# Will this change to a Trainium2 kernel pass its check?

The kernel runs 3 model parts in a row (mamba780, stable3, mt5d) on the 8 cores of one Trainium2 chip. It is written with Tile and Bass and kept as a source tree under src/, which a build step joins into one file. The check builds it, runs it in the instruction-level simulator with the race detector on, and compares the outputs with a reference. The source before the change passes.

## The change

~~~diff
--- a/src/common/exchange.py
+++ b/src/common/exchange.py
@@ -9,10 +9,8 @@
     def send(self, mine):
         cc = self.handle
         cc.remote_dma_broadcast_einops(self.every, mine, remote_sem=cc.sems[0], repeat="R p f -> S p R f")
-        trigger = cc.last_trigger
         cc.wait_inc(cc.sems[0], ARRIVALS, acquire=[self.every])
         self.block.__exit__(None, None, None)
-        return trigger
 def gather(k, every, mine):
-    return Gather(k, every).send(mine)
+    Gather(k, every).send(mine)
 
--- a/src/common/stream.py
+++ b/src/common/stream.py
@@ -4,8 +4,8 @@
     def __init__(self, k, lists):
         self.k, self.waiting = k, [load for loads in lists for load in loads]
         self.held = None
-    def hold(self, trigger):
-        self.held = trigger
+    def hold(self, arrived):
+        self.held = arrived
     def reach(self, stage):
         order, rows = self.k.arena.order, self.k.arena.rows
         later = []
@@ -14,7 +14,7 @@
                 piece = PIECE if name.startswith("s_") else None
                 load = self.k.nc.sync.dma_start(out=self.k[name][index], in_=source, max_dma_last_dim=piece)
                 if self.held is not None:
-                    follow(self.k, load, self.held, "bulk load after a send")
+                    follow(self.k, load, self.held, "bulk load after a gather")
                     self.held = None
             else:
                 later.append((name, index, source))
--- a/src/mamba780/outproj.py
+++ b/src/mamba780/outproj.py
@@ -7,11 +7,12 @@
     return exchange.Gather(k, k["m_all"][:].bitcast(F32))
 def project(k, gather):
     nc, every = k.nc, k["m_all"]
-    k.stream.hold(gather.send(k["m_pack"][:].bitcast(F32)))
+    gather.send(k["m_pack"][:].bitcast(F32))
     nc.scalar.preload_act_table_set("natural_log_exp_and_others")
     pe.warm(k, 1, k["m_pack"][:, :CH], WARM)
     total = k["m_rms"][:]
-    nc.vector.tensor_reduce(out=total, in_=every[:].bitcast(F32)[:, :, CH // 2], axis=AX.X, op=ALU.add)
+    arrived = nc.vector.tensor_reduce(out=total, in_=every[:].bitcast(F32)[:, :, CH // 2], axis=AX.X, op=ALU.add)
+    k.stream.hold(arrived)
     inverse_root(k, total, total, 1.0 / INNER, EPS)
     ps = k.bank(0, (P, OUT), F32, "m_ps_out")
     pe.chain(k, ps[:], [(every[:, r, c * T : (c + 1) * T], k["m_wo"][:, r * CC + c, :]) for r in range(8) for c in range(CC)])
@@ -21,7 +22,6 @@
     for n, (a, b) in enumerate(PARTS):
         nc.vector.bn_stats(out=stat[:, 6 * n : 6 * n + 6], in_=out[:, a:b])
 def hand_over(k, every):
-    send = exchange.gather(k, every[:].bitcast(F32), k["m_out"][:].bitcast(F32))
-    k.stream.hold(send)
-    k.nc.sync.dma_start(out=k.outs[0][:, :].rearrange("p (r n) -> p r n", r=8), in_=every[:, :, :OUT])
+    exchange.gather(k, every[:].bitcast(F32), k["m_out"][:].bitcast(F32))
+    k.nc.gpsimd.dma_start(out=k.outs[0][:, :].rearrange("p (r n) -> p r n", r=8), in_=every[:, :, :OUT])
 
--- a/src/mamba780/plan.py
+++ b/src/mamba780/plan.py
@@ -3,10 +3,10 @@
 ROWS = [
     ("m_x", (P, D), BF16, "boot", "mamba_norm"),
     ("m_xs", (P, OUT), BF16, "boot", "mamba_out"),
-    ("m_small", (1, 3 * HEADS), BF16, "boot", "mamba_norm"),
+    ("m_small", (1, 3 * HEADS), BF16, "boot", "mamba_in"),
     ("m_ga", (P, KC), BF16, "boot", "mamba_norm"),
-    ("m_go", (CC, P), BF16, "boot", "mamba_norm"),
-    ("m_taps", (TAPS, UC * P), BF16, "boot", "mamba_norm"),
+    ("m_go", (CC, P), BF16, "boot", "mamba_in"),
+    ("m_taps", (TAPS, UC * P), BF16, "boot", "mamba_in"),
     ("m_wdt", (P, KC, HEADS), BF16, "boot", "mamba_in"),
     ("m_wu", (P, KC, UC * P), BF16, "boot", "mamba_in"),
     ("m_wz", (P, KC, CH), BF16, "boot", "mamba_in"),
@@ -17,9 +17,9 @@
     ("m_ht", (P, KC, T), BF16, "mamba_norm", "mamba_in"),
     ("m_vec", (P, 3 * HEADS), F32, "mamba_norm", "mamba_decay"),
     ("m_gcol", (P, CC), F32, "mamba_norm", "mamba_mix"),
-    ("m_tcol", (P, UC, TAPS), BF16, "mamba_norm", "mamba_norm"),
+    ("m_tcol", (P, UC, TAPS), BF16, "mamba_norm", "mamba_in"),
     ("m_diag", (P, UC, TAPS, P), BF16, "mamba_norm", "mamba_conv"),
-    ("m_scol", (P, CC), F32, "mamba_norm", "mamba_norm"),
+    ("m_scol", (P, CC), F32, "mamba_norm", "mamba_in"),
     ("m_sdiag", (P, CC, P), BF16, "mamba_norm", "mamba_mix"),
     ("m_ut", (P, UC, T + 4), BF16, "boot", "mamba_conv"),
     ("m_gate", (P, CC, T), F32, "mamba_in", "mamba_mix"),
--- a/src/schedule.py
+++ b/src/schedule.py
@@ -18,10 +18,10 @@
     pe.warm(k, 7, k["ones"][:], 36)
     gather = mamba_out.open_gather(k)
     k.enter("mamba_norm")
-    mamba_norm.vectors(k)
     mamba_norm.norm(k)
     k.enter("mamba_in")
     dt = inproj.steps(k)
+    mamba_norm.vectors(k)
     k.enter("mamba_decay")
     decay.step_sizes(k, dt)
     decay.fades(k)
@@ -39,8 +39,8 @@
     mamba_out.hand_over(k, k["s_y0"])
 def stable(k):
     stable_norm.vectors(k)
+    stable_norm.norm(k)
     k.enter("stable_norm")
-    stable_norm.norm(k)
     stable_norm.plain_row(k)
     k.enter("stable_qkv")
     qkv.residual(k)
--- a/src/stable3/config.py
+++ b/src/stable3/config.py
@@ -12,7 +12,7 @@
 EPS = 1e-6
 GROUP = 8
 OCTETS = 16
-FOLD = (1, 2)
+RUN = 10
 HALF = 64
 VALUES = OCTETS * GROUP * E + 64
 SHARDS = {
--- a/src/stable3/norm.py
+++ b/src/stable3/norm.py
@@ -19,7 +19,7 @@
     nc, stat, mean = k.nc, k["s_stat"], k["s_mean"]
     sent = k["s_y0"][:].bitcast(F32)[:, :, OUT // 2 :].rearrange("p r (n s) -> p r n s", n=2)
     parts = stat[:, :16].rearrange("p (r n) s -> p r n s", n=2)
-    nc.vector.tensor_copy(parts, sent)
+    k.stream.hold(nc.vector.tensor_copy(parts, sent))
     nc.vector.tensor_copy(stat[:, 16:], stat[:, :11])
     nc.vector.bn_aggr(out=mean[:, :2], in_=stat[:])
     inverse_root(k, mean[:, 2:3], mean[:, 1:2], 1.0, EPS)
--- a/src/stable3/outproj.py
+++ b/src/stable3/outproj.py
@@ -12,5 +12,5 @@
     exchange.gather(k, k["s_every"][:], k["s_out"][:])
 def store(k):
     every = k["s_every"]
-    k.nc.sync.dma_start(out=k.outs[1][:, :], in_=every[:].rearrange("p r n -> p (r n)"))
+    k.nc.gpsimd.dma_start(out=k.outs[1][:, :], in_=every[:].rearrange("p r n -> p (r n)"))
 
--- a/src/stable3/plan.py
+++ b/src/stable3/plan.py
@@ -1,6 +1,6 @@
 from src.common.base import BF16, F32, P, at
 from src.mamba780.config import SLOT
-from src.stable3.config import B, CH, D, E, FOLD, GROUP, HALF, HEADS, KC, OCTETS, S, TILES, TURN, VALUES, WIDE
+from src.stable3.config import B, CH, D, E, GROUP, HALF, HEADS, KC, OCTETS, S, TILES, TURN, VALUES, WIDE
 ROWS = [
     ("s_y0", (P, 8, SLOT), BF16, "mamba_hand", "stable_norm"),
     ("s_x2", (P, D), BF16, "stable_norm", "stable_qkv"),
@@ -8,16 +8,16 @@
     ("s_turn", (1, 2 * TURN), BF16, "boot", "stable_norm"),
     ("s_wq", (P, KC, CH), BF16, "boot", "stable_pairs"),
     ("s_wk", (P, KC, CH), BF16, "mamba_hand", "stable_t0"),
-    ("s_wv", (P, KC, CH), BF16, "mamba_hand", "stable_t0"),
+    ("s_wv", (P, KC, CH), BF16, "stable_norm", "stable_t0"),
     *((f"s_k{t}{a}", (P, HALF, E), BF16, "stable_norm", f"stable_t{t}") for t in range(TILES) for a in range(2)),
     *((f"s_v{t}", (P, VALUES), BF16, "stable_norm" if t < 2 else "stable_t1", f"stable_t{t}") for t in range(TILES)),
     ("s_wo", (E, 32, CH), BF16, "stable_t1", "stable_out"),
     ("s_gb", (P, 2, KC), F32, "mamba_norm", "stable_norm"),
     ("s_cs", (P, 2, 2 * TURN), F32, "mamba_norm", "stable_t0"),
-    ("s_stat", (P, 27, 6), F32, "stable_norm", "stable_norm"),
-    ("s_mean", (P, 4), F32, "stable_norm", "stable_norm"),
-    ("s_xn", (P, WIDE), BF16, "stable_norm", "stable_norm"),
-    ("s_ht", (P, KC, B), BF16, "stable_norm", "stable_t0"),
+    ("s_stat", (P, 27, 6), F32, "mamba_hand", "stable_norm"),
+    ("s_mean", (P, 4), F32, "mamba_hand", "stable_norm"),
+    ("s_xn", (P, WIDE), BF16, "mamba_hand", "stable_norm"),
+    ("s_ht", (P, KC, B), BF16, "mamba_hand", "stable_t0"),
     ("s_qkv", (B, 3, CH), BF16, "stable_pairs", "stable_t0"),
     ("s_res", (B, CH), BF16, "stable_qkv", "stable_out"),
     ("s_rot", (P, 2, TILES, 2 * TURN), F32, "stable_pairs", "stable_t0"),
@@ -26,7 +26,7 @@
     ("s_vn", (P, TILES, E), F32, "stable_t0", "stable_t2"),
     ("s_new", (P, TILES), F32, "stable_t0", "stable_t2"),
     *((f"s_prod{a}", (P, HALF, E), BF16, "stable_pairs", "stable_t2") for a in range(2)),
-    *((f"s_flat{a}", (P, E // FOLD[a], HALF), BF16, "stable_t0", "stable_t2") for a in range(2)),
+    ("s_s", (P, TILES, S), F32, "stable_t0", "stable_t2"),
     ("s_soft", (P, TILES, 8), F32, "stable_t0", "stable_t2"),
     ("s_p", (P, TILES, S), BF16, "stable_t0", "stable_t2"),
     *((f"s_{n}{a}", (P, GROUP, P), BF16, "stable_t0", "stable_t2") for n in ("pm", "pt") for a in range(2)),
--- a/src/stable3/qkv.py
+++ b/src/stable3/qkv.py
@@ -5,11 +5,11 @@
     pid = k.pid("sync")
     k.nc.sync.dma_start(out=k["s_res"][:], in_=k["s_x2"][FIRST : FIRST + B, ds(pid * CH, CH)])
 def project(k, n):
-    ps = k.bank(n, (B, CH), F32, "s_ps_qkv")
+    ps = k.bank(n + 1, (B, CH), F32, "s_ps_qkv")
     pe.chain(k, ps[:], [(k["s_ht"][:, c, :], k["s_w" + "qkv"[n]][:, c, :]) for c in range(KC)])
     k.nc.scalar.copy(k["s_qkv"][:, n, :], ps[:])
 def pairs(k, first, count):
-    ps = k.bank(3, (P, TILES, 512), F32, "s_ps_pair")
+    ps = k.bank(4, (P, TILES, 512), F32, "s_ps_pair")
     row = ps[:, :, : count * E].rearrange("p t (n e) -> p t n e", e=E)
     for t in range(TILES):
         pe.chain(k, row[:, t], [(k["pick"][:, t, h, :], k["s_qkv"][:, first : first + count, h * E : (h + 1) * E]) for h in range(HEADS)])
--- a/src/stable3/scores.py
+++ b/src/stable3/scores.py
@@ -1,23 +1,24 @@
 from src.common import pe
 from src.common.base import ALU, AX, F32, FN, P, spread
-from src.stable3.config import E, FOLD, HALF, S, SCALE
+from src.stable3.config import E, HALF, RUN, SCALE
 def scores(k, t):
     nc = k.nc
-    ps = k.bank(6, (P, S), F32, "s_ps_s")
     q = spread(k["s_q"][:, t, :], 1, HALF)
     for a in range(2):
-        prod, flat = k[f"s_prod{a}"], k[f"s_flat{a}"]
+        prod = k[f"s_prod{a}"]
         nc.vector.tensor_tensor(out=prod[:], in0=k[f"s_k{t}{a}"][:], in1=q, op=ALU.mult)
-        n = E
-        for _ in range(FOLD[a] - 1):
-            n //= 2
-            nc.vector.tensor_tensor(out=prod[:, :, :n], in0=prod[:, :, :n], in1=prod[:, :, n : 2 * n], op=ALU.add)
-        nc.scalar.copy(flat[:].rearrange("p e s -> p s e"), prod[:, :, :n])
-        pe.chain(k, ps[:, a * HALF : (a + 1) * HALF], [(k["ident"][:], flat[:, e, :]) for e in range(n)], first=a == 0)
-    return ps
+        ps = k.bank(2 * a, (P, 2, 512), F32, "s_ps_s")
+        part = HALF // 2
+        for g in range(2):
+            rows = prod[:, g * part : (g + 1) * part]
+            out = ps[:, g, : part * RUN].rearrange("p (s e) -> p s e", e=RUN)
+            pe.chain(k, out, [(k["ident"][:], rows[:, :, e : e + RUN]) for e in range(0, E, RUN)])
+        sums = k["s_s"][:, t, a * HALF : (a + 1) * HALF].rearrange("p (g s) -> p g s", g=2)
+        nc.vector.tensor_reduce(out=sums, in_=ps[:, :, : part * RUN].rearrange("p g (s e) -> p g s e", e=RUN), axis=AX.X, op=ALU.add)
+    return k["s_s"][:, t, :]
 def softmax(k, t, s):
     nc, soft = k.nc, k["s_soft"][:, t]
-    s, new = s[:], k["s_new"][:, t : t + 1]
+    new = k["s_new"][:, t : t + 1]
     top, shift, total, fresh = (soft[:, n : n + 1] for n in range(4))
     nc.vector.tensor_reduce(out=top, in_=s, axis=AX.X, op=ALU.max)
     nc.vector.tensor_scalar(out=shift, in0=top, scalar1=new, scalar2=-SCALE, op0=ALU.max, op1=ALU.mult)
--- a/src/stable3/values.py
+++ b/src/stable3/values.py
@@ -10,7 +10,7 @@
     out = pm[:].rearrange("m i (g p) -> m i g p", g=GROUP)
     nc.vector.tensor_scalar(out=k["s_p"][:, t, :], in0=k["s_p"][:, t, :], scalar1=inverse, scalar2=None, op0=ALU.mult)
     nc.vector.tensor_tensor(out=out, in0=spread(p, 2, GROUP), in1=mask, op=ALU.mult)
-    ps = k.bank(t % 2, (P, GROUP, P), BF16, "s_ps_pt")
+    ps = k.bank(4 + t % 2, (P, GROUP, P), BF16, "s_ps_pt")
     for i in range(GROUP):
         pe.flip(k, ps[:, i, :], pm[:, i, :])
     nc.scalar.copy(k[f"s_pt{t % 2}"][:], ps[:])
~~~

## Review

The diff moves stage bounds in two plan files, reorders norm and vectors, and changes hold, scores and banks. Which files make up src, so that the arena, bank and stream code can be found?

~~~text
$ wc -l src/*
    1 src/NAME
  206 src/build.py
   49 src/common/arena.py
   22 src/common/base.py
   27 src/common/consts.py
   17 src/common/exchange.py
   16 src/common/kernel.py
    7 src/common/norms.py
    4 src/common/order.py
   12 src/common/pe.py
   21 src/common/stream.py
   27 src/main.py
   22 src/mamba780/config.py
    9 src/mamba780/conv.py
   25 src/mamba780/decay.py
   21 src/mamba780/inproj.py
   29 src/mamba780/mix.py
   34 src/mamba780/norm.py
   26 src/mamba780/outproj.py
   59 src/mamba780/plan.py
   30 src/mt5d/attention.py
   17 src/mt5d/config.py
   25 src/mt5d/cross.py
   23 src/mt5d/ffn.py
   25 src/mt5d/memory.py
   14 src/mt5d/norm.py
   57 src/mt5d/plan.py
   32 src/mt5d/selfattn.py
   73 src/schedule.py
   25 src/stable3/config.py
   47 src/stable3/norm.py
   15 src/stable3/outproj.py
   57 src/stable3/plan.py
   38 src/stable3/qkv.py
   27 src/stable3/scores.py
   31 src/stable3/values.py
 1170 total
~~~

The listing names 36 files, with memory placement likely in src/common/arena.py and stage order in src/schedule.py. How does the arena place rows, check stages, and hand out banks?

~~~text
$ cat -n src/common/arena.py | sed -n '1,49p'
1	from src.common.base import P, WORD
2	SBUF_BYTES = 212_800
3	ALIGN = 64
4	BANK = 2048
5	BANKS = 8
6	def width(shape, dtype):
7	    n = WORD[dtype]
8	    for s in shape[1:]:
9	        n *= s
10	    return n
11	class Arena:
12	    def __init__(self, tc, stages, rows):
13	        self.tc, self.order = tc, {s: i for i, s in enumerate(stages)}
14	        self.rows = {r[0]: r for r in rows}
15	        assert len(self.rows) == len(rows), "a tile name is used twice"
16	        self.offset = self._place(rows)
17	        self.tiles, self.counts = {}, {}
18	    def _life(self, row):
19	        a, b = self.order[row[3]], self.order[row[4]]
20	        assert a <= b, row
21	        return a, b
22	    def _place(self, rows):
23	        offset, placed = {}, []
24	        for row in sorted(rows, key=lambda r: (-width(r[1], r[2]), self._life(r)[0])):
25	            size = -(-width(row[1], row[2]) // ALIGN) * ALIGN
26	            a, b = self._life(row)
27	            taken = sorted((o, o + s) for o, s, c, d in placed if a <= d and c <= b)
28	            at = 0
29	            for lo, hi in taken:
30	                if at + size <= lo:
31	                    break
32	                at = max(at, hi)
33	            assert at + size <= SBUF_BYTES, f"no room for {row[0]}: {at + size} bytes"
34	            offset[row[0]] = at
35	            placed.append((at, size, a, b))
36	        self.used = max(o + s for o, s, _, _ in placed)
37	        return offset
38	    def open(self, stack):
39	        self.sbuf = stack.enter_context(self.tc.sbuf_pool(name="arena", bufs=1))
40	        self.psum = stack.enter_context(self.tc.psum_pool(name="banks", bufs=1))
41	    def __getitem__(self, name):
42	        if name not in self.tiles:
43	            _, shape, dtype, _, _ = self.rows[name]
44	            self.tiles[name] = self.sbuf.tile(list(shape), dtype, name=name, offset=self.offset[name])
45	        return self.tiles[name]
46	    def bank(self, first, shape, dtype, name):
47	        n = self.counts[name] = self.counts.get(name, 0) + 1
48	        assert first * BANK + width(shape, dtype) <= BANKS * BANK and shape[0] <= P
49	        return self.psum.tile(list(shape), dtype, name=f"{name}_{n}", offset=first * BANK)
~~~

The listing gives src/schedule.py 73 lines and the diff moves two calls in it. In what order are the stages entered, and what runs inside each one?

~~~text
$ cat -n src/schedule.py | sed -n '1,73p'
1	from src.common import pe
2	from src.common.base import F32, P
3	from src.mamba780 import conv, decay, inproj
4	from src.mamba780 import mix as mamba_mix
5	from src.mamba780 import norm as mamba_norm
6	from src.mamba780 import outproj as mamba_out
7	from src.mt5d import cross, ffn, memory, selfattn
8	from src.stable3 import norm as stable_norm
9	from src.stable3 import outproj as stable_out
10	from src.stable3 import qkv, scores, values
11	from src.stable3.config import B, HEADS, TILES
12	STAGES = [
13	    "boot", "mamba_norm", "mamba_in", "mamba_decay", "mamba_conv", "mamba_mix", "mamba_out", "mamba_hand",
14	    "stable_norm", "stable_qkv", "stable_pairs", "stable_t0", "stable_t1", "stable_t2", "stable_out",
15	    "mt5_self", "mt5_cross", "mt5_ffn", "end",
16	]
17	def mamba(k):
18	    pe.warm(k, 7, k["ones"][:], 36)
19	    gather = mamba_out.open_gather(k)
20	    k.enter("mamba_norm")
21	    mamba_norm.vectors(k)
22	    mamba_norm.norm(k)
23	    k.enter("mamba_in")
24	    dt = inproj.steps(k)
25	    k.enter("mamba_decay")
26	    decay.step_sizes(k, dt)
27	    decay.fades(k)
28	    inproj.channels(k)
29	    inproj.gate(k)
30	    k.enter("mamba_conv")
31	    conv.conv(k)
32	    k.enter("mamba_mix")
33	    mamba_mix.links(k)
34	    mamba_mix.values(k)
35	    mamba_mix.mix(k)
36	    k.enter("mamba_out")
37	    mamba_out.project(k, gather)
38	    k.enter("mamba_hand")
39	    mamba_out.hand_over(k, k["s_y0"])
40	def stable(k):
41	    stable_norm.vectors(k)
42	    k.enter("stable_norm")
43	    stable_norm.norm(k)
44	    stable_norm.plain_row(k)
45	    k.enter("stable_qkv")
46	    qkv.residual(k)
47	    k.enter("stable_pairs")
48	    qkv.query(k)
49	    mix = k.bank(7, (P, HEADS * B), F32, "s_ps_mix")
50	    for t in range(TILES):
51	        k.enter(f"stable_t{t}")
52	        values.clear_pads(k, t)
53	        s = scores.scores(k, t)
54	        if t == 0:
55	            qkv.key_and_value(k)
56	        scores.softmax(k, t, s)
57	        values.weights(k, t)
58	        values.mix(k, t, mix)
59	    values.finish(k, mix)
60	    k.enter("stable_out")
61	    stable_out.send(k)
62	    memory.transpose(k)
63	    stable_out.project(k)
64	    stable_out.hand_over(k)
65	    memory.keys(k)
66	    stable_out.store(k)
67	def mt5(k):
68	    k.enter("mt5_self")
69	    selfattn.run(k, memory.values)
70	    k.enter("mt5_cross")
71	    cross.run(k)
72	    k.enter("mt5_ffn")
73	    ffn.run(k)
~~~

Arena lines 24 to 35 place rows first fit by stage lifetime, and schedule lines 12 to 73 show the stage order and the calls in the stages. The change moves banks. Which source lines take PSUM banks, and with what first bank and shape, over the whole tree?

~~~text
$ grep -rnE '\.bank\(' src
src/stable3/norm.py:8:    g = k.bank(6, (P, 2 * KC), BF16, "s_ps_g")
src/stable3/norm.py:11:    ps = k.bank(6, (P, 2 * TURN), F32, "s_ps_turn")
src/stable3/norm.py:34:        ps = k.bank(bank, (P, b - a, P), BF16, "s_ps_ht")
src/stable3/values.py:13:    ps = k.bank(t % 2, (P, GROUP, P), BF16, "s_ps_pt")
src/stable3/outproj.py:8:    ps = k.bank(0, (B, CH), F32, "s_ps_out")
src/stable3/scores.py:6:    ps = k.bank(6, (P, S), F32, "s_ps_s")
src/stable3/qkv.py:8:    ps = k.bank(n, (B, CH), F32, "s_ps_qkv")
src/stable3/qkv.py:12:    ps = k.bank(3, (P, TILES, 512), F32, "s_ps_pair")
src/mamba780/mix.py:5:    ps = k.bank(7, (P, T), F32, "m_ps_link")
src/mamba780/mix.py:9:    ps = k.bank(3, (P, CC, P), BF16, "m_ps_val")
src/mamba780/mix.py:17:    ps = k.bank(6, (P, CC, T), F32, "m_ps_mix")
src/mamba780/mix.py:25:    ss = k.bank(7, (P, 1), F32, "m_ps_ss")
src/mamba780/norm.py:7:    ps = k.bank(6, (P, 3 * HEADS), F32, "m_ps_vec")
src/mamba780/norm.py:13:    col = k.bank(7, (P, 2, 512), BF16, "m_ps_col")
src/mamba780/norm.py:29:        ps = k.bank(4 + half, (P, KC // 2, T), BF16, "m_ps_ht")
src/mamba780/inproj.py:5:    ps = k.bank(6, (P, HEADS), F32, "m_ps_dt")
src/mamba780/inproj.py:14:    ps = k.bank(0, (P, UC, T), F32, "m_ps_u")
src/mamba780/inproj.py:19:    ps = k.bank(2, (P, CC, T), F32, "m_ps_z")
src/mamba780/decay.py:16:    run = k.bank(6, (P, HEADS), F32, "m_ps_run")
src/mamba780/decay.py:19:    ps = k.bank(4, (P, HEADS, T), F32, "m_ps_fade")
src/mamba780/conv.py:5:    ps = k.bank(0, (P, UC, T), F32, "m_ps_conv")
src/mamba780/outproj.py:16:    ps = k.bank(0, (P, OUT), F32, "m_ps_out")
src/schedule.py:49:    mix = k.bank(7, (P, HEADS * B), F32, "s_ps_mix")
src/common/pe.py:7:    ps = k.bank(bank, (P, view.shape[-1]), F32, "warm")
src/common/kernel.py:10:        return self.arena.bank(*args)
src/mt5d/selfattn.py:14:    v = k.bank(2, (T, CH), F32, "t_ps_v")
src/mt5d/selfattn.py:17:    s = k.bank(3, (T, HEADS, T), F32, "t_ps_s")
src/mt5d/selfattn.py:21:    pt = k.bank(4, (T, HEADS, T), BF16, "t_ps_pt")
src/mt5d/selfattn.py:22:    mix = k.bank(5, (P, 2, T), F32, "t_ps_mix")
src/mt5d/norm.py:10:    ps = k.bank(7, (P, KC, T), BF16, "t_ps_ht")
src/mt5d/cross.py:11:    mix = k.bank(5, (P, 2, T), F32, "t_ps_cmix")
src/mt5d/cross.py:13:        s = k.bank(2 * (h % 2), (T, 2, 512), F32, "t_ps_cs")
src/mt5d/cross.py:18:        pt = k.bank(4, (P, MC, T), BF16, "t_ps_cpt")
src/mt5d/memory.py:8:        ps = k.bank(2, (P, KC, P), BF16, "t_ps_mem")
src/mt5d/memory.py:17:            ps = k.bank(6, (E, M // 2), F32, "t_ps_ck")
src/mt5d/memory.py:23:        ps = k.bank(2, (P, CH), F32, "t_ps_cv")
src/mt5d/attention.py:5:    ps = k.bank(bank, (E, HEADS, T), F32, name)
src/mt5d/attention.py:25:    ps = k.bank(0, (T, 2, 512), F32, "t_ps_o")
src/mt5d/ffn.py:8:    gate, up = (k.bank(b, (P, FC, T), F32, "t_ps_ff") for b in (2, 3))
src/mt5d/ffn.py:16:    ps = k.bank(0, (T, 2, 512), F32, "t_ps_down")
~~~

The scores rewrite imports E, HALF, RUN and SCALE from the stable3 config, where the diff sets RUN to 10. What are those constants, and does RUN of 10 divide E?

~~~text
$ cat -n src/stable3/config.py | sed -n '1,25p'
1	from src.common.base import ALL
2	B, D = 96, 2560
3	FIRST = 32
4	WIDE = 1536
5	KC = D // 128
6	WC = WIDE // 128
7	HEADS, E, S = 4, 80, 128
8	CH = HEADS * E
9	TILES = 3
10	TURN = 10
11	SCALE = 0.111803399
12	EPS = 1e-6
13	GROUP = 8
14	OCTETS = 16
15	FOLD = (1, 2)
16	HALF = 64
17	VALUES = OCTETS * GROUP * E + 64
18	SHARDS = {
19	    "stable3_w_q": (None, ALL),
20	    "stable3_w_k": (None, ALL),
21	    "stable3_w_v": (None, ALL),
22	    "stable3_k_past": (None, ALL, None, None),
23	    "stable3_v_past": (None, ALL, None, None),
24	    "stable3_w_o": (None, ALL),
25	}
~~~

The mamba plan carries moved rows. Which lifetimes do m_small, m_go, m_taps, m_tcol and their neighbours have?

~~~text
$ cat -n src/mamba780/plan.py | sed -n '1,59p'
1	from src.common.base import BF16, F32, P, at, ds
2	from src.mamba780.config import CC, CH, D, HEADS, KC, OUT, PACK, SLOT, T, TAPS, UC
3	ROWS = [
4	    ("m_x", (P, D), BF16, "boot", "mamba_norm"),
5	    ("m_xs", (P, OUT), BF16, "boot", "mamba_out"),
6	    ("m_small", (1, 3 * HEADS), BF16, "boot", "mamba_norm"),
7	    ("m_ga", (P, KC), BF16, "boot", "mamba_norm"),
8	    ("m_go", (CC, P), BF16, "boot", "mamba_norm"),
9	    ("m_taps", (TAPS, UC * P), BF16, "boot", "mamba_norm"),
10	    ("m_wdt", (P, KC, HEADS), BF16, "boot", "mamba_in"),
11	    ("m_wu", (P, KC, UC * P), BF16, "boot", "mamba_in"),
12	    ("m_wz", (P, KC, CH), BF16, "boot", "mamba_in"),
13	    ("m_wo", (P, 8 * CC, OUT), BF16, "boot", "mamba_out"),
14	    ("m_junk", (P, D), BF16, "mamba_norm", "mamba_norm"),
15	    ("m_xn", (P, D), BF16, "mamba_norm", "mamba_norm"),
16	    ("m_scale", (P, 1), F32, "mamba_norm", "mamba_norm"),
17	    ("m_ht", (P, KC, T), BF16, "mamba_norm", "mamba_in"),
18	    ("m_vec", (P, 3 * HEADS), F32, "mamba_norm", "mamba_decay"),
19	    ("m_gcol", (P, CC), F32, "mamba_norm", "mamba_mix"),
20	    ("m_tcol", (P, UC, TAPS), BF16, "mamba_norm", "mamba_norm"),
21	    ("m_diag", (P, UC, TAPS, P), BF16, "mamba_norm", "mamba_conv"),
22	    ("m_scol", (P, CC), F32, "mamba_norm", "mamba_norm"),
23	    ("m_sdiag", (P, CC, P), BF16, "mamba_norm", "mamba_mix"),
24	    ("m_ut", (P, UC, T + 4), BF16, "boot", "mamba_conv"),
25	    ("m_gate", (P, CC, T), F32, "mamba_in", "mamba_mix"),
26	    ("m_step", (P, 4, HEADS), F32, "mamba_decay", "mamba_mix"),
27	    ("m_dta", (P, HEADS), F32, "mamba_decay", "mamba_decay"),
28	    ("m_nrun", (P, HEADS), F32, "mamba_decay", "mamba_decay"),
29	    ("m_fade", (P, HEADS, T), BF16, "mamba_decay", "mamba_mix"),
30	    ("m_us", (P, UC, T), BF16, "mamba_conv", "mamba_mix"),
31	    ("m_link", (P, HEADS, T), BF16, "mamba_mix", "mamba_mix"),
32	    ("m_vdt", (P, CH), BF16, "mamba_mix", "mamba_mix"),
33	    ("m_y", (P, CC, T), F32, "mamba_mix", "mamba_mix"),
34	    ("m_sq", (P, CC, T), BF16, "mamba_mix", "mamba_mix"),
35	    ("m_pack", (P, PACK), BF16, "mamba_mix", "mamba_out"),
36	    ("m_all", (P, 8, PACK), BF16, "boot", "mamba_out"),
37	    ("m_rms", (P, 1), F32, "mamba_out", "mamba_out"),
38	    ("m_out", (P, SLOT), BF16, "mamba_out", "mamba_hand"),
39	]
40	def loads(k):
41	    i, pid = k.ins, k.pid("sync")
42	    yield "m_x", at[:], i["mamba780_x"][:, :]
43	    yield "m_ga", at[:], i["mamba780_g_a"][:].rearrange("(p c) -> p c", p=P)
44	    yield "m_wdt", at[:], i["mamba780_w_dt"][:, :].rearrange("(p c) n -> p c n", p=P)
45	    wu = i["mamba780_w_u"].rearrange("(p c) n -> p c n", p=P)
46	    wz = i["mamba780_w_z"].rearrange("(p c) n -> p c n", p=P)
47	    for a, b in ((0, 6), (6, 12)):
48	        yield "m_wu", at[:, a:b, :CH], wu[:, a:b, ds(pid * CH, CH)]
49	        yield "m_wu", at[:, a:b, CH:], wu[:, a:b, 8 * CH :]
50	        if a == 0:
51	            for n, name in enumerate(("dt_bias", "a_log", "skip")):
52	                yield "m_small", at[:, n * HEADS : (n + 1) * HEADS], i[f"mamba780_{name}"][:].unsqueeze(0)
53	            yield "m_taps", at[:, :CH], i["mamba780_taps"][:, ds(pid * CH, CH)]
54	            yield "m_taps", at[:, CH:], i["mamba780_taps"][:, 8 * CH :]
55	            yield "m_go", at[:], i["mamba780_g_o"][:].rearrange("(c p) -> c p", p=P)
56	    for a, b in ((0, 6), (6, 12)):
57	        yield "m_wz", at[:, a:b, :], wz[:, a:b, :]
58	    yield "m_xs", at[:], i["mamba780_x"][:, ds(pid * OUT, OUT)]
59	    yield "m_wo", at[:], i["mamba780_w_o"][:, :].rearrange("(c p) n -> p c n", p=P)
~~~

The schedule puts vectors first in mamba_norm before the change and after steps with it. Which tiles and banks do vectors and norm read and write in the mamba norm?

~~~text
$ cat -n src/mamba780/norm.py | sed -n '1,34p'
1	from src.common import pe
2	from src.common.base import ALU, BF16, F32, FN, P, spread
3	from src.common.norms import rms_scale
4	from src.mamba780.config import CC, CH, D, EPS, HEADS, KC, T, TAPS, UC
5	def vectors(k):
6	    nc = k.nc
7	    ps = k.bank(6, (P, 3 * HEADS), F32, "m_ps_vec")
8	    pe.chain(k, ps[:], [(k["ones"][:1, :], k["m_small"][:])])
9	    nc.vector.tensor_copy(k["m_vec"][:], ps[:])
10	    for half in range(2):
11	        rows = slice(64 * half, 64 * half + 64)
12	        nc.vector.tensor_copy(k["m_scol"][rows, :], k["m_vec"][rows, 2 * HEADS + half :: 2])
13	    col = k.bank(7, (P, 2, 512), BF16, "m_ps_col")
14	    for m in range(UC):
15	        pe.flip(k, col[:, 0, TAPS * m : TAPS * m + TAPS], k["m_taps"][:, m * P : (m + 1) * P])
16	    pe.flip(k, col[:, 1, :CC], k["m_go"][:])
17	    nc.vector.tensor_copy(k["m_tcol"][:], col[:, 0, : UC * TAPS].rearrange("p (m j) -> p m j", j=TAPS))
18	    nc.vector.tensor_copy(k["m_gcol"][:], col[:, 1, :CC])
19	    for m in range(UC):
20	        nc.gpsimd.tensor_tensor(out=k["m_diag"][:, m], in0=spread(k["ident"][:], 1, TAPS), in1=spread(k["m_tcol"][:, m], 2, P), op=ALU.mult)
21	    nc.gpsimd.tensor_tensor(out=k["m_sdiag"][:], in0=spread(k["ident"][:], 1, CC), in1=spread(k["m_scol"][:], 2, P), op=ALU.mult)
22	    nc.gpsimd.memset(k["m_ut"][:, :, :3], 0.0)
23	def norm(k):
24	    nc = k.nc
25	    rms_scale(k, k["m_scale"][:], k["m_x"][:], k["m_junk"][:], EPS)
26	    nc.vector.tensor_scalar(out=k["m_xn"][:], in0=k["m_x"][:], scalar1=k["m_scale"][:], scalar2=None, op0=ALU.mult)
27	    xn = k["m_xn"][:].rearrange("t (p c) -> t c p", c=KC)
28	    for half in range(2):
29	        ps = k.bank(4 + half, (P, KC // 2, T), BF16, "m_ps_ht")
30	        a = half * KC // 2
31	        for c in range(KC // 2):
32	            pe.flip(k, ps[:, c, :], xn[:, a + c, :])
33	        g = k["m_ga"][:, a : a + KC // 2]
34	        nc.vector.tensor_tensor(out=k["m_ht"][:, a : a + KC // 2, :], in0=ps[:], in1=spread(g, 2, T), op=ALU.mult)
~~~

Schedule lines 23 to 29 put steps, channels and gate around the moved call. Which tiles, banks and vector rows do steps, channels and gate use in the in-projection?

~~~text
$ cat -n src/mamba780/inproj.py | sed -n '1,21p'
1	from src.common import pe
2	from src.common.base import F32, FN, P
3	from src.mamba780.config import CC, HEADS, KC, T, UC
4	def steps(k):
5	    ps = k.bank(6, (P, HEADS), F32, "m_ps_dt")
6	    pe.chain(k, ps[:], [(k["m_ht"][:, c, :], k["m_wdt"][:, c, :]) for c in range(KC)])
7	    return ps
8	def project(k, ps, weight, chunks):
9	    for c in range(KC):
10	        for m in range(chunks):
11	            opens = c == 0 and m % 4 == 0
12	            k.nc.tensor.matmul(ps[:, m, :], weight[:, c, m * P : (m + 1) * P], k["m_ht"][:, c, :], start=opens, stop=c == KC - 1, skip_group_check=True)
13	def channels(k):
14	    ps = k.bank(0, (P, UC, T), F32, "m_ps_u")
15	    project(k, ps, k["m_wu"], UC)
16	    k.nc.scalar.copy(k["m_ut"][:, :2, 3 : 3 + T], ps[:, :2, :])
17	    k.nc.vector.tensor_copy(k["m_ut"][:, 2:, 3 : 3 + T], ps[:, 2:, :])
18	def gate(k):
19	    ps = k.bank(2, (P, CC, T), F32, "m_ps_z")
20	    project(k, ps, k["m_wz"], CC)
21	    k.nc.scalar.activation(out=k["m_gate"][:], in_=ps[:], func=FN.Silu)
~~~

Inproj lines 5 to 7 return m_ps_dt at bank 6, and norm line 7 takes bank 6 again for m_ps_vec, so the moved vectors call now falls between the write and the later read of m_ps_dt. How does decay read dt, and does that read need m_vec?

~~~text
$ cat -n src/mamba780/decay.py | sed -n '1,25p'
1	from src.common import pe
2	from src.common.base import ALU, F32, FN, P
3	from src.mamba780.config import HEADS, T
4	def step_sizes(k, ps):
5	    nc, s = k.nc, k["m_step"]
6	    z, a, dt = s[:, 0], s[:, 1], s[:, 2]
7	    nc.vector.tensor_tensor(out=z, in0=ps[:], in1=k["m_vec"][:, :HEADS], op=ALU.add)
8	    nc.scalar.activation(out=a, in_=z, func=FN.Abs)
9	    nc.scalar.activation(out=a, in_=a, func=FN.Exp, scale=-1.0)
10	    nc.scalar.activation(out=a, in_=a, func=FN.Ln, bias=1.0)
11	    nc.vector.scalar_tensor_tensor(out=dt, in0=z, scalar=0.0, in1=a, op0=ALU.max, op1=ALU.add)
12	    nc.scalar.activation(out=s[:, 3], in_=k["m_vec"][:, HEADS : 2 * HEADS], func=FN.Exp)
13	    nc.vector.scalar_tensor_tensor(out=k["m_dta"][:], in0=dt, scalar=-1.0, in1=s[:, 3], op0=ALU.mult, op1=ALU.mult)
14	def fades(k):
15	    nc = k.nc
16	    run = k.bank(6, (P, HEADS), F32, "m_ps_run")
17	    pe.chain(k, run[:], [(k["upto"][:], k["m_dta"][:])])
18	    nc.vector.tensor_scalar(out=k["m_nrun"][:], in0=run[:], scalar1=-1.0, scalar2=None, op0=ALU.mult)
19	    ps = k.bank(4, (P, HEADS, T), F32, "m_ps_fade")
20	    for h in range(HEADS):
21	        row = k["m_dta"][:, h : h + 1].broadcast_to([P, P])
22	        pe.chain(k, ps[:, h, :], [(row, k["upto"][:]), (k["ident"][:], k["future"][:])])
23	    for h in range(HEADS):
24	        nc.scalar.activation(out=k["m_fade"][:, h, :], in_=ps[:, h, :], func=FN.Exp, bias=k["m_nrun"][:, h : h + 1])
25	    nc.scalar.preload_act_table(FN.Silu)
~~~

Decay line 7 reads m_ps_dt and m_vec in one instruction. Arena line 49 makes each bank a Tile allocation with an explicit offset. Where do the Tile pages state the rule for placed tiles and their release?

~~~text
$ grep -rnE 'offset=N|pool\.tile\(|placed tile|last use|last reader|released? tile' docs
(library or docs, not printed)
~~~

The docs grep pointed to docs/trainium-docs/programming-models/02-tile.md line 48 for placed tiles. What must a first write over older bytes wait for?

~~~text
$ cat -n docs/trainium-docs/programming-models/02-tile.md | sed -n '44,72p'
(library or docs, not printed)
~~~

Line 48 of the Tile page says that the first write to a tile placed with offset= waits for the last use of tiles written earlier on its bytes. Line 62 says that the compile ends in a deadlock when a single instruction takes its input from one tile and puts its output in a second tile sharing those bytes. Line 48 leaves open whether earlier means program order or scheduled order. The bank 6 pair at src/mamba780/inproj.py line 5 and src/mamba780/norm.py line 7 weighs most. Does the check refuse the changed kernel with a cycle of waits?

## Verdict

1. The change calls mamba_norm.vectors after inproj.steps and before decay.step_sizes. Before, schedule lines 21 to 26 ran vectors first, so m_ps_vec was finished when m_ps_dt took its bank.
2. inproj line 5 places m_ps_dt in bank 6 and line 7 returns it unread. norm line 7 places m_ps_vec in bank 6 as well.
3. decay line 7 reads m_ps_dt together with m_vec; norm line 9 writes m_vec from m_ps_vec. The Tile page, line 48, makes a first write wait for the last use of tiles written earlier on its bytes.
4. So the m_ps_vec matmul waits for decay line 7, which waits for m_vec, which waits for that matmul: a cycle, which line 62 of that page says stops the compile in a like case.
5. Open: whether "earlier" is traced or scheduled order. If scheduled, m_ps_dt likely still goes first, since mamba plan lines 42 to 55 load m_x, m_ga and m_wdt ahead of m_small.
6. The scores rewrite: PSUM groups take 32 times 10, or 320, of 512 words, and RUN 10 divides E 80; banks 0 to 3 for sums, 4 to 6 for pairs, 7 for mix do not collide while live.
7. The rows of moved vectors have lifetimes stretched to match. The hold on sync, the gpsimd stores and SBUF room were not worked through, so they stay open at lower weight.

Forecast: deadlock.

## The check

~~~text
tile_stack_mamba780_stable3_mt5d.py: 34 modules, 998 lines
E   concourse.bass_interp.DeadlockException: Deadlock detected!
E   Tile m_ps_vec_1_246 (needed by I-247, InstMatmult from src/common/pe.py:5) is waiting for a slot of tag 'offset=12288 bytes=2048 bufs=1 align_bytes=32' of pool 'banks' (bufs=1); all of that tag's slots are held by m_ps_dt_1_233.
E   Tile t_mix_1347 (needed by I-1348, InstMemset from src/mt5d/memory.py:6) is waiting for a slot of tag 'offset=119296 bytes=384 bufs=1 align_bytes=32' of pool 'arena' (bufs=1); live tiles on the bytes of that tag's free slots: s_k11_602.
E   Tile t_wq_1131 (needed by I-1132, InstDMACopy from src/common/stream.py:15) is waiting for a slot of tag 'offset=106752 bytes=2304 bufs=1 align_bytes=32' of pool 'arena' (bufs=1); live tiles on the bytes of that tag's free slots: s_k10_600.
E   Tile t_wk_1133 (needed by I-1134, InstDMACopy from src/common/stream.py:15) is waiting for a slot of tag 'offset=109056 bytes=2304 bufs=1 align_bytes=32' of pool 'arena' (bufs=1); live tiles on the bytes of that tag's free slots: s_k10_600, s_k11_602.
E   Tile t_wv_1135 (needed by I-1136, InstDMACopy from src/common/stream.py:15) is waiting for a slot of tag 'offset=111360 bytes=2304 bufs=1 align_bytes=32' of pool 'arena' (bufs=1); live tiles on the bytes of that tag's free slots: s_k11_602.
E   Tile t_wcq_1137 (needed by I-1138, InstDMACopy from src/common/stream.py:15) is waiting for a slot of tag 'offset=113664 bytes=2304 bufs=1 align_bytes=32' of pool 'arena' (bufs=1); live tiles on the bytes of that tag's free slots: s_k11_602.
E   Tile t_wg_1334 (needed by I-1335, InstDMACopy from src/common/stream.py:15) is waiting for a slot of tag 'offset=100608 bytes=3072 bufs=1 align_bytes=32' of pool 'arena' (bufs=1); live tiles on the bytes of that tag's free slots: s_k10_600.
E   Tile t_wu_1336 (needed by I-1337, InstDMACopy from src/common/stream.py:15) is waiting for a slot of tag 'offset=103680 bytes=3072 bufs=1 align_bytes=32' of pool 'arena' (bufs=1); live tiles on the bytes of that tag's free slots: s_k10_600.
E   If the tiles on a line above must be live at the same time, raise bufs= for their tag or give some of them another tag.
E   If tiles on the same bytes must be live at the same time, give one of them other bytes, for example with offset= or a larger ring window.
Core 0 deadlocked waiting for tile slot m_ps_vec_1_246 (space=PSUM, bytes=262144, tag=Some("offset=12288 bytes=2048 bufs=1 align_bytes=32_banks_98")) in I-247
Core 0 deadlocked waiting for tile slot t_mix_1347 (space=SB, bytes=49152, tag=Some("offset=119296 bytes=384 bufs=1 align_bytes=32_arena_95")) in I-1348
Core 0 deadlocked waiting for tile slot t_wq_1131 (space=SB, bytes=294912, tag=Some("offset=106752 bytes=2304 bufs=1 align_bytes=32_arena_95")) in I-1132
Core 0 deadlocked waiting for tile slot t_wk_1133 (space=SB, bytes=294912, tag=Some("offset=109056 bytes=2304 bufs=1 align_bytes=32_arena_95")) in I-1134
Core 0 deadlocked waiting for tile slot t_wv_1135 (space=SB, bytes=294912, tag=Some("offset=111360 bytes=2304 bufs=1 align_bytes=32_arena_95")) in I-1136
Core 0 deadlocked waiting for tile slot t_wcq_1137 (space=SB, bytes=294912, tag=Some("offset=113664 bytes=2304 bufs=1 align_bytes=32_arena_95")) in I-1138
Core 0 deadlocked waiting for tile slot t_wg_1334 (space=SB, bytes=393216, tag=Some("offset=100608 bytes=3072 bufs=1 align_bytes=32_arena_95")) in I-1335
Core 0 deadlocked waiting for tile slot t_wu_1336 (space=SB, bytes=393216, tag=Some("offset=103680 bytes=3072 bufs=1 align_bytes=32_arena_95")) in I-1337
(cores stuck: [0]; every core's waits and its program are in check.log)
1 failed
~~~

## Finding the cause

The answer was yes: the message names m_ps_vec_1_246 waiting for the slot at offset 12288, held by m_ps_dt_1_233. The bank grep showed m_ps_val at bank 3 and m_ps_z at bank 2. What are T, CC, UC and HEADS, and does m_ps_z or m_ps_u reach bank 3?

~~~text
$ cat -n src/mamba780/config.py | sed -n '1,22p'
1	from src.common.base import ALL
2	T, D, INNER, STATE = 128, 1536, 3072, 128
3	KC = D // 128
4	HEADS, E = 6, 64
5	CH = HEADS * E
6	CC = CH // 128
7	UC = CC + 2
8	TAPS = 4
9	OUT = D // 8
10	EPS = 1e-5
11	PARTS = ((0, 64), (64, 192))
12	SLOT = OUT + 24
13	PACK = CH + 2
14	SHARDS = {
15	    "mamba780_w_z": (None, ALL),
16	    "mamba780_w_dt": (None, ALL),
17	    "mamba780_dt_bias": (ALL,),
18	    "mamba780_a_log": (ALL,),
19	    "mamba780_skip": (ALL,),
20	    "mamba780_g_o": (ALL,),
21	    "mamba780_w_o": (None, ALL),
22	}
~~~

The message puts the stuck matmul at src/common/pe.py line 5, and the warm function there takes a bank too. How do chain, flip and warm take their banks and start flags?

~~~text
$ cat -n src/common/pe.py | sed -n '1,12p'
1	from src.common.base import F32, P
2	def chain(k, out, pairs, first=True, last=True):
3	    pairs = list(pairs)
4	    for i, (lhs, rhs) in enumerate(pairs):
5	        k.nc.tensor.matmul(out, lhs, rhs, start=first and i == 0, stop=last and i == len(pairs) - 1, skip_group_check=True)
6	def warm(k, bank, view, n):
7	    ps = k.bank(bank, (P, view.shape[-1]), F32, "warm")
8	    for _ in range(n):
9	        k.nc.tensor.matmul(ps[:], k["ident"][:], view, start=True, stop=True, skip_group_check=True)
10	def flip(k, out, in_):
11	    n = in_.shape[0]
12	    k.nc.tensor.transpose(out, in_, k["ident"][:n, :n])
~~~

m_ps_val at src/mamba780/mix.py line 9 is the mamba tile on bank 3 in the bank grep. What does it wait on, so that m_ps_vec could use bank 3 before it?

~~~text
$ cat -n src/mamba780/mix.py | sed -n '1,29p'
1	from src.common import pe
2	from src.common.base import ALU, BF16, F32, FN, P, spread
3	from src.mamba780.config import CC, CH, E, HEADS, T
4	def links(k):
5	    ps = k.bank(7, (P, T), F32, "m_ps_link")
6	    pe.chain(k, ps[:], [(k["m_us"][:, CC, :], k["m_us"][:, CC + 1, :])])
7	    k.nc.vector.tensor_tensor(out=k["m_link"][:], in0=k["m_fade"][:], in1=spread(ps[:], 1, HEADS), op=ALU.mult)
8	def values(k):
9	    ps = k.bank(3, (P, CC, P), BF16, "m_ps_val")
10	    for c in range(CC):
11	        pe.flip(k, ps[:, c, :], k["m_us"][:, c, :])
12	    dt = spread(k["m_step"][:, 2], 2, E)
13	    val = ps[:].rearrange("p c n -> p (c n)").rearrange("p (h e) -> p h e", e=E)
14	    k.nc.vector.tensor_tensor(out=k["m_vdt"][:].rearrange("p (h e) -> p h e", e=E), in0=val, in1=dt, op=ALU.mult)
15	def mix(k):
16	    nc = k.nc
17	    ps = k.bank(6, (P, CC, T), F32, "m_ps_mix")
18	    for c in range(CC):
19	        pe.chain(k, ps[:, c, :], [(k["m_sdiag"][:, c, :], k["m_us"][:, c, :])], first=c == 0, last=False)
20	    for h in range(HEADS):
21	        half = slice(64 * (h % 2), 64 * (h % 2) + 64)
22	        pe.chain(k, ps[half, h // 2, :], [(k["m_vdt"][:, h * E : (h + 1) * E], k["m_link"][:, h, :])], first=False)
23	    nc.vector.tensor_tensor(out=k["m_y"][:], in0=ps[:], in1=k["m_gate"][:], op=ALU.mult)
24	    nc.scalar.activation(out=k["m_sq"][:], in_=k["m_y"][:], func=FN.Square)
25	    ss = k.bank(7, (P, 1), F32, "m_ps_ss")
26	    pe.chain(k, ss[:], [(k["m_sq"][:, c, :], k["ones"][:, :1]) for c in range(CC)])
27	    pack = k["m_pack"]
28	    nc.vector.tensor_tensor(out=pack[:, :CH].rearrange("p (c t) -> p c t", t=T), in0=k["m_y"][:], in1=spread(k["m_gcol"][:], 2, T), op=ALU.mult)
29	    nc.vector.tensor_copy(pack[:, CH:].bitcast(F32), ss[:])
~~~

The message also names t_mix and t_wq waiting for s_k10 and s_k11, later in the schedule. Which lines of check.log show m_ps_dt, m_ps_vec, m_vec or m_step?

~~~text
$ grep -rnE 'm_ps_dt|m_ps_vec|m_vec|m_step' check.log
20169:Core 0 deadlocked waiting for tile slot m_ps_vec_1_246 (space=PSUM, bytes=262144, tag=Some("offset=12288 bytes=2048 bufs=1 align_bytes=32_banks_98")) in instruction I-247
20307:E   Tile m_ps_vec_1_246 (needed by I-247, InstMatmult from src/common/pe.py:5) is waiting for a slot of tag 'offset=12288 bytes=2048 bufs=1 align_bytes=32' of pool 'banks' (bufs=1); all of that tag's slots are held by m_ps_dt_1_233.
~~~

The config gives T 128, CC 3 and UC 5: m_ps_u takes 2560 bytes in banks 0 and 1, m_ps_z 1536 bytes in bank 2, so neither reaches bank 3. The m_ps_val transposes there read m_us, a tile of stage mamba_conv. check.log ties I-247 to m_ps_vec. Does m_ps_vec in bank 3 remove the cycle, and does the kernel then pass?

The message names m_ps_vec_1_246 waiting for the slot at offset 12288, bank 6, held by m_ps_dt_1_233. Line 5 of src/mamba780/inproj.py takes bank 6 for m_ps_dt, and line 7 of src/mamba780/norm.py takes it again for m_ps_vec. Line 7 of src/mamba780/decay.py, which reads m_ps_dt, also reads m_vec, and line 9 of norm.py writes m_vec from m_ps_vec. So the matmul waits for a release that waits for that read, which waits for the matmul. The change set this off in src/schedule.py by moving mamba_norm.vectors(k) behind inproj.steps(k). The other slot waits name s_k10 and s_k11, tiles of later stages, and are likely consequences.

~~~diff
--- a/src/mamba780/norm.py
+++ b/src/mamba780/norm.py
@@ -4,7 +4,7 @@
 from src.mamba780.config import CC, CH, D, EPS, HEADS, KC, T, TAPS, UC
 def vectors(k):
     nc = k.nc
-    ps = k.bank(6, (P, 3 * HEADS), F32, "m_ps_vec")
+    ps = k.bank(3, (P, 3 * HEADS), F32, "m_ps_vec")
     pe.chain(k, ps[:], [(k["ones"][:1, :], k["m_small"][:])])
     nc.vector.tensor_copy(k["m_vec"][:], ps[:])
     for half in range(2):
~~~

The build should order the kernel, since m_ps_vec no longer waits for m_ps_dt, and the simulated run is likely to pass. The hold on sync, the gpsimd stores and the longer tile lifetimes were not worked through, so a second fault remains possible.

~~~text
tile_stack_mamba780_stable3_mt5d.py: 34 modules, 998 lines
Relative error of output 0 in the simulator: 3.954e-03
Relative error of output 1 in the simulator: 5.103e-03
Relative error of output 2 in the simulator: 7.989e-03
1 passed
~~~

## Why

The change calls `mamba_norm.vectors` after `inproj.steps` in src/schedule.py, while `m_ps_dt` (src/mamba780/inproj.py) and `m_ps_vec` (src/mamba780/norm.py) both lie in PSUM bank 6. Line 7 of src/mamba780/decay.py reads `m_ps_dt` together with `m_vec`, which line 9 of norm.py copies from `m_ps_vec`. The matmul into `m_ps_vec` therefore waits for a slot whose holder still has a reader that needs that matmul's result. Tile's scheduler stopped at the build, naming `m_ps_vec_1_246` as waiting and `m_ps_dt_1_233` as holding the slot. Moving `m_ps_vec` to bank 3, the one edit made, let the check pass with the new order kept.

In these sources, sharing bank 6 held with `vectors` called before `steps` and failed with `steps` called first, and that second order held once `m_ps_vec` had bank 3.

Read before the verdict: src/common/arena.py:1-49, src/schedule.py:1-73, src/stable3/config.py:1-25, src/mamba780/plan.py:1-59, src/mamba780/norm.py:1-34, src/mamba780/inproj.py:1-21, src/mamba780/decay.py:1-25, docs/trainium-docs/programming-models/02-tile.md:44-72.
